# Will this change to a Trainium2 kernel pass its check?

The kernel runs 4 model parts in a row (aimv2, gmlpb, mamba370, rnnt) on the 8 cores of one Trainium2 chip. It is written with Tile and Bass and kept as a source tree under src/, which a build step joins into one file. The check builds it, runs it in the instruction-level simulator with the race detector on, and compares the outputs with a reference. The source before the change passes.

## The change

~~~diff
--- a/src/aimv2/attention.py
+++ b/src/aimv2/attention.py
@@ -43,8 +43,8 @@
         self.env.nc.tensor.transpose(out=self.back, in_=self.o[:], identity=self.env.consts.ident[:])
     def emit(self):
         self.env.nc.scalar.copy(out=self.out, in_=self.back.rearrange("p (c n) -> p c n", c=self.out.shape[1]))
-def pipelined(env, qkv, mix, tiles):
-    blocks = [Block(env, qkv, mix, i, 3 * (n % 2), (6, 7)) for n, i in enumerate(tiles)]
+def pipelined(env, qkv, jobs):
+    blocks = [Block(env, qkv, mix, i, 3 * (n % 2), (6, 7)) for n, (mix, i) in enumerate(jobs)]
     for b in blocks[:2]:
         b.scores()
         b.top_of_row()
@@ -64,8 +64,10 @@
         if n:
             blocks[n - 1].emit()
         b.divide()
+        yield n
     b.turn_back(b.ps[1])
     b.emit()
+    yield n + 1
 def in_background(env, qkv, mix, tiles):
     for i in tiles:
         b = Block(env, qkv, mix, i, 4, (7, 7))
--- a/src/aimv2/mlp.py
+++ b/src/aimv2/mlp.py
@@ -1,6 +1,6 @@
 from src.aimv2.config import DK, GROUP, HT, LOADS
 from src.common.env import ACT, ALU
-from src.common.tables import EXP_TANH, use
+from src.common.tables import EXP_TANH, LOG_EXP, use
 N = 96
 def silu_times(env, out, tmp, gate, up):
     nc = env.nc
@@ -35,7 +35,9 @@
                     w, m = self.w[m0 + i]
                     for k in range(DK):
                         nc.tensor.matmul(ps[:, j, i, :], w[:, j, k, 128 * m : 128 * m + 128], h2[:, k, :], start=k == 0, stop=k == DK - 1)
+            env.background("c", 1)
             silu_times(env, self.hid[:, m0 : m0 + GROUP, :], env.tile("act_ab")[:], ps[:, 0], ps[:, 1])
+        use(env, LOG_EXP)
         for _ in self.project(0, 3):
             pass
         return self.y0T
--- a/src/aimv2/mlp_tp.py
+++ b/src/aimv2/mlp_tp.py
@@ -30,7 +30,7 @@
                         yield
             silu_times(env, hid[:n, m, :], env.tile("act_c")[:n], *(p[:n].rearrange("p r c -> p (r c)") for p in ps))
             yield
-        banks, part = env.banks([5, 6]), env.tile("part_c")
+        banks, part = env.banks([4, 5]), env.tile("part_c")
         for d in range(DK):
             ps = banks.tile([128, CORES, C])
             for m, (_, n) in enumerate(TP_TILES):
--- a/src/aimv2/norm_in.py
+++ b/src/aimv2/norm_in.py
@@ -39,24 +39,23 @@
         for j, ps in enumerate(self.ps):
             at = 128 * (2 * pair + j)
             self.env.nc.vector.tensor_copy(out=self.qkv.hT[:, :, at : at + 128], in_=ps[:])
-    def run(self):
+    def run(self, before_last):
         env, qkv, pairs = self.env, self.qkv, TILES // 2
         use(env, LOG_EXP)
-        warm(env, 14)
+        warm(env, 11)
         for n in range(pairs):
             self.squares(n)
-            qkv.store()
             if n:
                 self.store(n - 1)
             self.scale(n)
             self.turn()
-            if n == 1:
+            if n == 0:
                 qkv.fold()
-            if n < 2:
-                warm(env, 5)
+            if n < 3:
+                warm(env, (6, 11, 4)[n])
             qkv.after_pair(n - 1)
+        before_last()
         self.store(pairs - 1)
-        qkv.store()
         qkv.after_pair(pairs - 1)
         qkv.store()
 def own_x(env, part):
--- a/src/aimv2/oproj.py
+++ b/src/aimv2/oproj.py
@@ -1,22 +1,26 @@
 from src.aimv2.config import D, DK, HEADS, PARTS
-from src.common.env import ALU
-from src.common.norms import rms_scale
+from src.common.env import ACT, ALU
+from src.common.norms import rsqrt
 def oproj(env, part, w_o, got, xT, vec, banks, rms_bank):
     nc, n = env.nc, PARTS[part][0]
     x2, xg, sq, rs, h2 = (env.tile(f"{k}_{part}") for k in ("x2", "xg", "sq", "rs", "h2"))
-    first = None
-    for bank, d0 in zip(banks, (0, DK // 2)):
-        ps = env.bank(bank, [128, DK // 2, n])
-        for d in range(DK // 2):
-            at = 128 * (d0 + d)
+    total, half, first = env.bank(rms_bank, [128, n]), DK // 2, None
+    for j in range(2):
+        ps, cut = env.bank(banks[j], [128, half, n]), slice(half * j, half * j + half)
+        for d in range(half):
+            at = 128 * (half * j + d)
             for k in range(HEADS):
                 nc.tensor.matmul(ps[:, d, :], w_o[:, k, at : at + 128], got[:, k, :], start=k == 0, stop=k == HEADS - 1)
-        cut = slice(d0, d0 + DK // 2)
         ins = nc.vector.tensor_tensor(out=x2[:, cut], in0=ps[:], in1=xT[:, cut], op=ALU.add)
         first = first or ins
+        nc.scalar.activation(out=sq[:, cut], in_=x2[:, cut], func=ACT.Square)
+        for d in range(half * j, half * j + half):
+            nc.vector.tensor_scalar(out=xg[:, d, :], in0=x2[:, d, :], scalar1=vec.col("g_m", d), scalar2=None, op0=ALU.mult)
     for d in range(DK):
-        nc.vector.tensor_scalar(out=xg[:, d, :], in0=x2[:, d, :], scalar1=vec.col("g_m", d), scalar2=None, op0=ALU.mult)
-    rms_scale(env, env.bank(rms_bank, [128, n])[:], sq[:], rs[:], x2[:], DK, D)
-    nc.vector.tensor_tensor(out=h2[:], in0=xg[:], in1=rs[:].unsqueeze(1).to_broadcast([128, DK, n]), op=ALU.mult)
+        nc.tensor.matmul(total[:], env.consts.ones[:], sq[:, d, :], start=d == 0, stop=d == DK - 1)
+    rsqrt(env, rs[:], total[:], 1.0 / D)
+    for j in range(2):
+        cut = slice(half * j, half * j + half)
+        nc.vector.tensor_tensor(out=h2[:, cut], in0=xg[:, cut], in1=rs[:].unsqueeze(1).to_broadcast([128, half, n]), op=ALU.mult)
     return x2, h2, first
 
--- a/src/aimv2/plan.py
+++ b/src/aimv2/plan.py
@@ -9,45 +9,45 @@
         "g_a16": Buf([128, DK], BF16, "start", "a_norm"),
         "g_a": Buf([128, DK], F32, "start", "a_norm"),
         "x_rs": Buf([128, 2], F32, "start", "a_norm", 4),
-        "hT": Buf([128, DK, T], BF16, "a_norm", "a_oproj"),
-        "w_qkv": Buf([128, 3, DK, E], BF16, "start", "a_oproj"),
-        "qT": Buf([128, T], BF16, "a_qkv", "m_in"),
-        "kT": Buf([128, T], BF16, "a_qkv", "m_in"),
-        "v": Buf([128, TILES, E], BF16, "a_qkv", "m_in"),
-        "att_p": Buf([128, T], BF16, "a_att", "m_in", 2),
-        "att_pt": Buf([128, TILES, 128], BF16, "a_att", "m_in", 2),
-        "att_s": Buf([128, 4], F32, "a_att", "m_in", 4),
-        "att_o": Buf([128, E], BF16, "a_att", "m_in", 2),
-        "w_o": Buf([128, HEADS, 1024], BF16, "a_norm", "m_in"),
+        "hT": Buf([128, DK, T], BF16, "a_norm", "a_att"),
+        "w_qkv": Buf([128, 3, DK, E], BF16, "start", "a_att"),
+        "qT": Buf([128, T], BF16, "a_qkv", "g_in"),
+        "kT": Buf([128, T], BF16, "a_qkv", "g_in"),
+        "v": Buf([128, TILES, E], BF16, "a_qkv", "g_in"),
+        "att_p": Buf([128, T], BF16, "a_att", "g_in", 2),
+        "att_pt": Buf([128, TILES, 128], BF16, "a_att", "g_in", 2),
+        "att_s": Buf([128, 4], F32, "a_att", "g_in", 4),
+        "att_o": Buf([128, E], BF16, "a_att", "g_in", 2),
+        "w_o": Buf([128, HEADS, 1024], BF16, "a_norm", "g_spat"),
         "w_dn0": Buf([128, HT, 512], BF16, "a_qkv", "a_mlp"),
         "w_dn1": Buf([128, HT, 512], BF16, "m_out", "end"),
         "hid_ab": Buf([128, HT, 96], BF16, "a_mlp", "end"),
         "act_ab": Buf([128, 2, 96], F32, "a_mlp", "a_mlp", 3),
-        "w_guC": Buf([128, 2, DK, 352], BF16, "m_mix", "r_mlp"),
-        "w_dnC": Buf([128, 3, 1024], BF16, "m_mix", "end"),
-        "h2_c_all": Buf([128, DK, 512], BF16, "m_mix", "r_mlp"),
-        "act_c": Buf([128, 512], F32, "r_rec", "end", 2),
-        "hid_c": Buf([128, 3, 512], BF16, "r_in", "end"),
-        "part_c": Buf([128, 8, DK, 64], BF16, "r_mlp", "end"),
-        "sums_c": Buf([128, 8, DK, 64], BF16, "r_mlp", "end"),
+        "w_guC": Buf([128, 2, DK, 352], BF16, "g_out", "r_mlp"),
+        "w_dnC": Buf([128, 3, 1024], BF16, "g_out", "end"),
+        "h2_c_all": Buf([128, DK, 512], BF16, "g_out", "r_mlp"),
+        "act_c": Buf([128, 512], F32, "m_in", "end", 2),
+        "hid_c": Buf([128, 3, 512], BF16, "m_in", "end"),
+        "part_c": Buf([128, 8, DK, 64], BF16, "r_in", "end"),
+        "sums_c": Buf([128, 8, DK, 64], BF16, "r_rec", "end"),
     }
     for i, (_, n) in enumerate(LOADS):
         b[f"w_gu{i}"] = Buf([128, 2, DK, 128 * n], BF16, "a_norm", "a_mlp")
-    for part, att, o, up, end in (("ab", "a_att", "a_oproj", "a_mlp", "end"), ("c", "a_oproj", "m_in", "m_mix", "end")):
+    for part, att, o, up, end in (("ab", "a_att", "a_oproj", "a_mlp", "end"), ("c", "a_att", "g_in", "m_in", "end")):
         n = PARTS[part][0]
         b |= {
             f"x_own_{part}": Buf([n, 1024], BF16, "a_norm", "a_att"),
-            f"xT_{part}": Buf([128, DK, n], BF16, "a_att", up),
+            f"xT_{part}": Buf([128, DK, n], BF16, "a_norm" if part == "ab" else "a_att", up),
             f"mix_{part}": Buf([128, HEADS, n], BF16, att, up),
-            f"got_{part}": Buf([128, HEADS, n], BF16, o, up),
+            f"got_{part}": Buf([128, HEADS, n], BF16, "start" if part == "ab" else o, up),
             f"x2_{part}": Buf([128, DK, n], F32, o, end),
             f"xg_{part}": Buf([128, DK, n], BF16, o, up),
             f"sq_{part}": Buf([128, DK, n], BF16, o, up),
             f"rs_{part}": Buf([128, n], F32, o, up),
             f"h2_{part}": Buf([128, DK, n], BF16, o, up),
-            f"y0T_{part}": Buf([128, DK, n], BF16, "a_mlp" if part == "ab" else "r_mlp", end),
+            f"y0T_{part}": Buf([128, DK, n], BF16, "a_mlp" if part == "ab" else "r_rec", end),
         }
         for half in range(2):
             b[f"y0_{part}{half}"] = Buf([n, 512], BF16, "g_in" if part == "ab" else "r_in", "end")
-    return b | vectors.bufs("aimv2", 8, "start", "a_att", "m_in")
+    return b | vectors.bufs("aimv2", 8, "start", "a_att", "g_in")
 
--- a/src/aimv2/qkv.py
+++ b/src/aimv2/qkv.py
@@ -12,9 +12,9 @@
         self.gain16, self.gain = self.env.tile("g_a16"), self.env.tile("g_a")
         self.env.stream.load(self.gain16[:], self.env.ins["aimv2_g_a"].rearrange("(p k) -> p k", k=DK))
     def fold(self):
-        self.env.nc.vector.tensor_copy(out=self.gain[:], in_=self.gain16[:])
+        self.env.nc.gpsimd.tensor_copy(out=self.gain[:], in_=self.gain16[:])
         for k in range(DK):
-            self.env.nc.vector.tensor_scalar(out=self.w[:, :, k, :], in0=self.w[:, :, k, :], scalar1=self.gain[:, k : k + 1], scalar2=None, op0=ALU.mult)
+            self.env.nc.gpsimd.tensor_scalar(out=self.w[:, :, k, :], in0=self.w[:, :, k, :], scalar1=self.gain[:, k : k + 1], scalar2=None, op0=ALU.mult)
     def project(self, j, t0, n):
         nc, ps, dst = self.env.nc, self.banks.tile([128, 512]), (self.qT, self.kT)[j]
         for k in range(DK):
@@ -43,9 +43,8 @@
         self.banks = self.env.banks([6, 7])
         for tiles in (range(4), range(4, 8), range(8, 10)):
             self.value(tiles)
-        self.project(0, 512, 256)
+        self.project(0, 512, 512)
         self.store()
-    def query_c(self):
-        self.project(0, 768, 512)
+        self.project(0, 1024, 256)
         self.store()
 
--- a/src/aimv2/stages.py
+++ b/src/aimv2/stages.py
@@ -21,28 +21,27 @@
         for key, tiles in (("k", (2, 3)), ("q", (4, 5)), ("v", (6, 7, 8, 9))):
             qkv.load(key)
             norm.load(tiles)
-        self.vec.load()
         env.load_pid()
         own = {"ab": own_x(env, "ab")}
+        self.vec.load()
         self.mlp.load_up(0, 1)
-        self.w_o, self.mix = env.tile("w_o"), env.tile("mix_ab")
+        self.w_o, self.got, self.mix = env.tile("w_o"), env.tile("got_ab"), {p: env.tile(f"mix_{p}") for p in PARTS}
         env.stream.load(self.w_o[:], env.ins["aimv2_w_o"].rearrange("(k p) d -> p k d", p=128))
         own["c"] = own_x(env, "c")
-        self.mlp.load_up(1, 3)
-        norm.run()
-        pipelined(env, qkv, self.mix, PARTS["ab"][1])
-        self.vec.turn(7)
-        self.xT = {"ab": own_xT(env, "ab", own["ab"], 6), "c": own_xT(env, "c", own["c"], 7)}
+        self.mlp.load_up(1, 5)
+        self.xT = {}
+        norm.run(lambda: self.xT.update(ab=own_xT(env, "ab", own["ab"], 6)))
+        for n in pipelined(env, qkv, [(self.mix["ab"], i) for i in range(6)] + [(self.mix["c"], i) for i in (6, 7)]):
+            if n == 6:
+                exchange(env, [(self.got[:], self.mix["ab"][:])], rearrange="R p S k -> S p R k")
+        self.xT["c"] = own_xT(env, "c", own["c"], 3)
+        self.vec.turn(4)
     def cross(self):
-        env, got = self.env, self.env.tile("got_ab")
-        exchange(env, [(got[:], self.mix[:])], rearrange="R p S k -> S p R k")
-        self.qkv.query_c()
-        mix_c = env.tile("mix_c")
-        env.background.add("c", in_background(env, self.qkv, mix_c, PARTS["c"][1]))
-        env.background.add("c", self.rest_of_c(mix_c))
-        env.background("c", 3)
-        self.x2, self.h2, first = oproj(env, "ab", self.w_o, got, self.xT["ab"], self.vec, [0, 1], 2)
+        env = self.env
+        self.x2, self.h2, first = oproj(env, "ab", self.w_o, self.got, self.xT["ab"], self.vec, [0, 1], 2)
         env.stream.hold(first)
+        env.background.add("c", in_background(env, self.qkv, self.mix["c"], (8, 9)))
+        env.background.add("c", self.rest_of_c())
     def feed_forward(self):
         env = self.env
         env.y0T = self.mlp.run(self.h2, self.x2)
@@ -56,9 +55,9 @@
         yield from self.mlp.project(1, 7)
         send(env, "ab", rows(env, "ab", env.y0T, 1, 7), 1, "bg")
         yield
-    def rest_of_c(self, mix):
+    def rest_of_c(self):
         env, got = self.env, self.env.tile("got_c")
-        exchange(env, [(got[:], mix[:])], "bg", rearrange="R p S k -> S p R k")
+        exchange(env, [(got[:], self.mix["c"][:])], "bg", rearrange="R p S k -> S p R k")
         yield
         x2, h2, _ = oproj(env, "c", self.w_o, got, self.xT["c"], self.vec, [4, 5], 6)
         yield
--- a/src/mamba370/conv.py
+++ b/src/mamba370/conv.py
@@ -2,7 +2,7 @@
 from src.common.tables import SILU, use
 from src.mamba370.config import T, TAPS
 def conv(env, prm, u, c):
-    nc, ps = env.nc, env.bank(4 + c % 2, [128, T])
+    nc, ps = env.nc, env.bank(6 + c % 2, [128, T])
     use(env, SILU)
     for j in range(TAPS):
         nc.tensor.matmul(ps[:], prm.diag[:, c, j, :], u[:, c, j : j + T], start=j == 0, stop=j == TAPS - 1)
--- a/src/mamba370/plan.py
+++ b/src/mamba370/plan.py
@@ -13,7 +13,7 @@
         "m_heads": Buf([128, 3, MYH], F32, "g_in", "m_mix"),
         "m_small": Buf([128, 3, MYH], BF16, "g_in", "m_in"),
         "m_skip": Buf([128, 2, 128], BF16, "g_in", "m_mix"),
-        "m_w_o": Buf([128, INNER // 128, OUT], BF16, "g_in", "r_rec"),
+        "m_w_o": Buf([128, INNER // 128, OUT], BF16, "g_spat", "r_rec"),
         "m_junk": Buf([64, 512], BF16, "m_in", "m_in"),
         "m_rs": Buf([64, 1], F32, "m_in", "m_in"),
         "m_h_rows": Buf([64, 512], BF16, "m_in", "m_in"),
--- a/src/rnnt/plan.py
+++ b/src/rnnt/plan.py
@@ -3,15 +3,15 @@
 from src.rnnt.config import D, DK, HID, HT, SEQS, STEPS, T
 def bufs():
     b = vectors.bufs("rnnt", 32, "g_in", "r_in", "end")
-    for key, k, n, born, dies in (("w_in", DK, 1536, "g_in", "r_in"), ("w_back", DK, 1536, "g_in", "r_rec"), ("w_o", DK, D, "m_out", "end"), ("w_mup", DK, HID, "m_out", "end"), ("w_mdown", HT, D, "m_out", "end")):
+    for key, k, n, born, dies in (("w_in", DK, 1536, "g_out", "r_in"), ("w_back", DK, 1536, "g_out", "r_rec"), ("w_o", DK, D, "m_out", "end"), ("w_mup", DK, HID, "m_out", "end"), ("w_mdown", HT, D, "m_out", "end")):
         b[f"r_{key}"] = Buf([128, k, n], BF16, born, dies)
     for key in ("state", "r", "z", "n", "d"):
         b[f"r_{key}"] = Buf([128, DK, SEQS], F32, "r_rec", "r_rec", 2)
     for gate in "rz":
         b[f"r_drive_{gate}"] = Buf([128, 2, STEPS, DK, SEQS], BF16, "r_in", "r_rec")
     return b | {
-        "r_h0": Buf([SEQS, D], BF16, "g_in", "r_in"),
-        "r_b_in": Buf([1, 1536], BF16, "g_in", "r_in"),
+        "r_h0": Buf([SEQS, D], BF16, "g_out", "r_in"),
+        "r_b_in": Buf([1, 1536], BF16, "g_out", "r_in"),
         "r_h0T": Buf([128, DK, SEQS], BF16, "r_in", "r_rec"),
         "r_trail": Buf([128, DK, STEPS, SEQS], BF16, "r_rec", "end"),
         "r_x": Buf([128, DK, T], F32, "r_mlp", "end"),
--- a/src/schedule.py
+++ b/src/schedule.py
@@ -5,6 +5,7 @@
 from src.common.background import Background
 from src.common.env import Env
 from src.common.stream import Stream
+from src.common.warm import warm
 from src.gmlpb import plan as gmlpb_plan
 from src.gmlpb.stages import Gmlpb
 from src.mamba370 import plan as mamba_plan
@@ -24,36 +25,37 @@
             aimv2, gmlpb, mamba, rnnt = Aimv2(env), Gmlpb(env), Mamba(env), Rnnt(env)
             aimv2.attend()
             aimv2.cross()
-            aimv2.mlp.load_up(3, 6)
+            aimv2.mlp.load_up(5, 6)
             gmlpb.prm.load()
             gmlpb.prm.load_pos()
             aimv2.mlp.load_down(0)
             aimv2.feed_forward()
             mamba.prm.load()
             gmlpb.prm.load_out()
-            rnnt.prm.load()
             gmlpb.enter(aimv2.first_rows)
-            bg("c", 5)
+            bg("c", 1)
+            warm(env, 10, 0)
             gmlpb.project()
             bg.add("m", mamba.prm.prepare())
-            bg("c", 5)
             bg("m", 4)
+            bg("c", 1)
             gmlpb.spatial()
-            mamba.prm.load_out(0, 6)
+            mamba.prm.load_out(0, 8)
             bg.finish("m")
-            bg("c", 5)
             gmlpb.finish()
+            rnnt.prm.load()
             mamba.enter()
-            bg("c", 4)
+            bg("c", 1)
+            warm(env, 10, 0)
             mamba.scan()
-            mamba.prm.load_out(6, 16)
+            mamba.prm.load_out(8, 16)
             for _ in mamba.prm.prepare_out():
                 pass
-            bg("c", 1)
+            bg("c", 12)
             mamba.finish()
             rnnt.prm.fetch("w_o", "w_mup", "w_mdown")
             aimv2.mlp.load_down(1)
-            bg("c", 1)
+            bg("c", 3)
             bg.add("y2", mamba.rest())
             rnnt.recur()
             rnnt.finish()
~~~

## Review

The diff turns pipelined into a generator while mix_c, banks 3 to 7 and the plan lifetimes move. The first hunk lies in src/aimv2/attention.py. Which PSUM banks and SBUF tiles does each Block use, and what does the background attention use?

~~~text
$ cat -n src/aimv2/attention.py | sed -n '1,80p'
1	from src.aimv2.config import CHUNKS, E, T, TILES
2	from src.common.arena import BF16, F32
3	from src.common.env import ACT, ALU, AX
4	from src.common.tokens import A, B0, C0
5	HALF = TILES // 2
6	def owner_view(mix, tile):
7	    t0 = 128 * tile
8	    n, col, t0 = (64, 0, t0) if t0 < B0 else (32, A, t0 - B0) if t0 < C0 else (64, 0, t0 - C0)
9	    return mix[:, t0 // n : (t0 + 128) // n, col : col + n]
10	class Block:
11	    def __init__(self, env, qkv, mix, i, s_bank, t_banks):
12	        self.env, self.qkv, self.i, self.out = env, qkv, i, owner_view(mix, i)
13	        self.s_bank, self.t_banks = s_bank, t_banks
14	    def scores(self):
15	        env, nc, qkv = self.env, self.env.nc, self.qkv
16	        self.s, st = env.bank(self.s_bank, [128, 1536]), env.tile("att_s")
17	        self.bias, self.total, self.inv = (st[:, j : j + 1] for j in range(3))
18	        for t0, n in CHUNKS:
19	            nc.tensor.matmul(self.s[:, t0 : t0 + n], qkv.qT[:, 128 * self.i : 128 * self.i + 128], qkv.kT[:, t0 : t0 + n], start=True, stop=True)
20	    def top_of_row(self):
21	        self.env.nc.vector.tensor_reduce(out=self.bias, in_=self.s[:, :T], axis=AX.X, op=ALU.max, negate=True)
22	    def exp(self):
23	        self.p, self.pt = self.env.tile("att_p"), self.env.tile("att_pt")
24	        self.env.nc.scalar.activation(out=self.p[:], in_=self.s[:, :T], func=ACT.Exp, bias=self.bias, accum_out=self.total)
25	    def turn(self):
26	        nc, self.ps = self.env.nc, [self.env.bank(b, [128, 8, 128], BF16) for b in self.t_banks]
27	        for h, ps in enumerate(self.ps):
28	            for j in range(HALF):
29	                nc.tensor.transpose(out=ps[:, j, :], in_=self.p[:, 128 * (HALF * h + j) : 128 * (HALF * h + j + 1)], identity=self.env.consts.ident[:])
30	            nc.vector.tensor_copy(out=self.pt[:, HALF * h : HALF * h + HALF, :], in_=ps[:, :HALF, :])
31	    def values(self):
32	        nc = self.env.nc
33	        self.acc = self.ps[1][:, HALF : HALF + 2, :].rearrange("p a b -> p (a b)").bitcast(F32)
34	        for j in range(TILES):
35	            nc.tensor.matmul(self.acc, self.pt[:, j, :], self.qkv.v[:, j, :], start=j == 0, stop=j == TILES - 1)
36	    def inverse(self):
37	        self.env.nc.vector.reciprocal(out=self.inv, in_=self.total)
38	    def divide(self):
39	        self.o = self.env.tile("att_o")
40	        self.env.nc.scalar.activation(out=self.o[:], in_=self.acc, func=ACT.Copy, scale=self.inv)
41	    def turn_back(self, bank):
42	        self.back = bank[:, HALF + 2, :]
43	        self.env.nc.tensor.transpose(out=self.back, in_=self.o[:], identity=self.env.consts.ident[:])
44	    def emit(self):
45	        self.env.nc.scalar.copy(out=self.out, in_=self.back.rearrange("p (c n) -> p c n", c=self.out.shape[1]))
46	def pipelined(env, qkv, mix, tiles):
47	    blocks = [Block(env, qkv, mix, i, 3 * (n % 2), (6, 7)) for n, i in enumerate(tiles)]
48	    for b in blocks[:2]:
49	        b.scores()
50	        b.top_of_row()
51	    blocks[0].exp()
52	    qkv.finish()
53	    for n, b in enumerate(blocks):
54	        if n + 1 < len(blocks):
55	            blocks[n + 1].exp()
56	        b.turn()
57	        if n:
58	            blocks[n - 1].turn_back(b.ps[0])
59	        if n + 2 < len(blocks):
60	            blocks[n + 2].scores()
61	            blocks[n + 2].top_of_row()
62	        b.values()
63	        b.inverse()
64	        if n:
65	            blocks[n - 1].emit()
66	        b.divide()
67	    b.turn_back(b.ps[1])
68	    b.emit()
69	def in_background(env, qkv, mix, tiles):
70	    for i in tiles:
71	        b = Block(env, qkv, mix, i, 4, (7, 7))
72	        b.scores()
73	        b.top_of_row()
74	        yield
75	        b.exp()
76	        yield
77	        b.turn()
78	        yield
79	        b.values()
80	        b.inverse()
~~~

Block.scores takes three banks from s_bank at line 16; the pipelined blocks use 0 to 2 or 3 to 5 plus 6 and 7, the background ones 4 to 6 plus 7. The moved background steps could now share banks with the foreground. How does src/aimv2/stages.py order own_xT, the two exchanges and the steps of c?

~~~text
$ cat -n src/aimv2/stages.py | sed -n '1,80p'
1	from src.aimv2.attention import in_background, pipelined
2	from src.aimv2.config import PARTS
3	from src.aimv2.emit import rows, send
4	from src.aimv2.mlp import Mlp
5	from src.aimv2.mlp_tp import MlpTp
6	from src.aimv2.norm_in import NormIn, own_x, own_xT
7	from src.aimv2.oproj import oproj
8	from src.aimv2.qkv import Qkv
9	from src.common.exchange import exchange
10	from src.common.vectors import Vectors
11	class Aimv2:
12	    def __init__(self, env):
13	        self.env, ins = env, env.ins
14	        self.vec = Vectors(env, "aimv2", [("g_m", ins["aimv2_g_m"], 128)])
15	        self.qkv, self.mlp = Qkv(env), Mlp(env)
16	    def attend(self):
17	        env, qkv = self.env, self.qkv
18	        norm = NormIn(env, qkv)
19	        norm.load([0, 1])
20	        qkv.load_gain()
21	        for key, tiles in (("k", (2, 3)), ("q", (4, 5)), ("v", (6, 7, 8, 9))):
22	            qkv.load(key)
23	            norm.load(tiles)
24	        self.vec.load()
25	        env.load_pid()
26	        own = {"ab": own_x(env, "ab")}
27	        self.mlp.load_up(0, 1)
28	        self.w_o, self.mix = env.tile("w_o"), env.tile("mix_ab")
29	        env.stream.load(self.w_o[:], env.ins["aimv2_w_o"].rearrange("(k p) d -> p k d", p=128))
30	        own["c"] = own_x(env, "c")
31	        self.mlp.load_up(1, 3)
32	        norm.run()
33	        pipelined(env, qkv, self.mix, PARTS["ab"][1])
34	        self.vec.turn(7)
35	        self.xT = {"ab": own_xT(env, "ab", own["ab"], 6), "c": own_xT(env, "c", own["c"], 7)}
36	    def cross(self):
37	        env, got = self.env, self.env.tile("got_ab")
38	        exchange(env, [(got[:], self.mix[:])], rearrange="R p S k -> S p R k")
39	        self.qkv.query_c()
40	        mix_c = env.tile("mix_c")
41	        env.background.add("c", in_background(env, self.qkv, mix_c, PARTS["c"][1]))
42	        env.background.add("c", self.rest_of_c(mix_c))
43	        env.background("c", 3)
44	        self.x2, self.h2, first = oproj(env, "ab", self.w_o, got, self.xT["ab"], self.vec, [0, 1], 2)
45	        env.stream.hold(first)
46	    def feed_forward(self):
47	        env = self.env
48	        env.y0T = self.mlp.run(self.h2, self.x2)
49	    def first_rows(self):
50	        self.env.y0_rows = rows(self.env, "ab", self.env.y0T, 0, 3)
51	        self.env.background.add("rest", self.rest())
52	    def rest(self):
53	        env = self.env
54	        send(env, "ab", env.y0_rows, 0, "bg")
55	        yield
56	        yield from self.mlp.project(1, 7)
57	        send(env, "ab", rows(env, "ab", env.y0T, 1, 7), 1, "bg")
58	        yield
59	    def rest_of_c(self, mix):
60	        env, got = self.env, self.env.tile("got_c")
61	        exchange(env, [(got[:], mix[:])], "bg", rearrange="R p S k -> S p R k")
62	        yield
63	        x2, h2, _ = oproj(env, "c", self.w_o, got, self.xT["c"], self.vec, [4, 5], 6)
64	        yield
65	        self.tp = MlpTp(env)
66	        self.tp.load()
67	        yield from self.tp.run(x2, h2)
68	        for half in range(2):
69	            send(env, "c", rows(env, "c", self.tp.y0T, half, 5), half, "bg")
70	            yield
~~~

The conv hunk moves to banks 6 and 7 while tile lifetimes are shifted. src/common/arena.py is imported by attention.py at line 2. How are SBUF tiles and PSUM banks placed?

~~~text
$ cat -n src/common/arena.py | sed -n '1,80p'
1	from dataclasses import dataclass
2	from math import prod
3	from concourse import mybir
4	BF16, F32 = mybir.dt.bfloat16, mybir.dt.float32
5	LIMIT, BANK = 206 * 1024, 2048
6	@dataclass
7	class Buf:
8	    shape: list
9	    dtype: object
10	    born: str
11	    dies: str
12	    slots: int = 1
13	    @property
14	    def bytes(self):
15	        size = prod(self.shape[1:]) * (2 if self.dtype == BF16 else 4)
16	        return (size + 31) // 32 * 32 * self.slots
17	def place(bufs, stages):
18	    at, done = {}, []
19	    for name, b in sorted(bufs.items(), key=lambda kv: (-kv[1].bytes, kv[0])):
20	        lo, hi = stages.index(b.born), stages.index(b.dies)
21	        assert lo <= hi, name
22	        off = 0
23	        for o, size, l, h in sorted(done):
24	            if l <= hi and lo <= h and o < off + b.bytes and off < o + size:
25	                off = o + size
26	        at[name] = off
27	        done.append((off, b.bytes, lo, hi))
28	    top = max(o + s for o, s, _, _ in done)
29	    assert top <= LIMIT, f"SBUF plan needs {top} of {LIMIT} bytes"
30	    return at
31	class Arena:
32	    def __init__(self, env, stages, bufs):
33	        self.bufs, self.at, self.count = bufs, place(bufs, stages), {}
34	        self.sbuf, self.psum = env.pool("arena"), env.psum_pool("banks")
35	    def tile(self, name, shape=None):
36	        b, n = self.bufs[name], self.count.get(name, 0)
37	        self.count[name] = n + 1
38	        off = self.at[name] + b.bytes // b.slots * (n % b.slots)
39	        return self.sbuf.tile(list(shape or b.shape), b.dtype, offset=off, name=f"{name}_{n}")
40	    def bank(self, i, shape, dtype=F32):
41	        n = self.count[i] = self.count.get(i, 0) + 1
42	        return self.psum.tile(list(shape), dtype, offset=BANK * i, name=f"bank{i}_{n}")
43	class Banks:
44	    def __init__(self, arena, banks):
45	        self.arena, self.banks, self.n = arena, list(banks), 0
46	    def tile(self, shape, dtype=F32):
47	        self.n += 1
48	        return self.arena.bank(self.banks[(self.n - 1) % len(self.banks)], shape, dtype)
~~~

Arena.bank makes a fresh psum.tile at offset 2048*i, so a newer tile on one of banks 4 to 7 lies at the same offset as an older one; mix tiles are made in attend before norm.run. Open hazards: unfinished c work across conv on banks 6 and 7, the mlp_tp banks 4 and 5, early mix_c and got_ab, shorter lifetimes. Where do the steps of c fall in src/schedule.py?

~~~text
$ cat -n src/schedule.py | sed -n '1,75p'
1	from concourse import mybir
2	from src.aimv2 import plan as aimv2_plan
3	from src.aimv2.stages import Aimv2
4	from src.common import consts, vectors
5	from src.common.background import Background
6	from src.common.env import Env
7	from src.common.stream import Stream
8	from src.gmlpb import plan as gmlpb_plan
9	from src.gmlpb.stages import Gmlpb
10	from src.mamba370 import plan as mamba_plan
11	from src.mamba370.stages import Mamba
12	from src.rnnt import plan as rnnt_plan
13	from src.rnnt.stages import Rnnt
14	E = mybir.EngineType
15	STAGES = "start a_norm a_qkv a_att a_oproj a_mlp g_in g_spat g_out m_in m_mix m_out r_in r_rec r_mlp end".split()
16	def run(tc, ins, outs):
17	    bufs = consts.BUFS | aimv2_plan.bufs() | gmlpb_plan.bufs() | mamba_plan.bufs() | rnnt_plan.bufs()
18	    with Env(tc, ins, outs, STAGES, bufs) as env:
19	        env.stream, env.background = Stream(env), Background()
20	        bg = env.background
21	        with tc.manual_schedule(engines={E.PE, E.Activation, E.DVE, E.SP}):
22	            vectors.clear_rows(env, ("aimv2", "gmlpb", "mamba", "rnnt"))
23	            env.consts = consts.Consts(env)
24	            aimv2, gmlpb, mamba, rnnt = Aimv2(env), Gmlpb(env), Mamba(env), Rnnt(env)
25	            aimv2.attend()
26	            aimv2.cross()
27	            aimv2.mlp.load_up(3, 6)
28	            gmlpb.prm.load()
29	            gmlpb.prm.load_pos()
30	            aimv2.mlp.load_down(0)
31	            aimv2.feed_forward()
32	            mamba.prm.load()
33	            gmlpb.prm.load_out()
34	            rnnt.prm.load()
35	            gmlpb.enter(aimv2.first_rows)
36	            bg("c", 5)
37	            gmlpb.project()
38	            bg.add("m", mamba.prm.prepare())
39	            bg("c", 5)
40	            bg("m", 4)
41	            gmlpb.spatial()
42	            mamba.prm.load_out(0, 6)
43	            bg.finish("m")
44	            bg("c", 5)
45	            gmlpb.finish()
46	            mamba.enter()
47	            bg("c", 4)
48	            mamba.scan()
49	            mamba.prm.load_out(6, 16)
50	            for _ in mamba.prm.prepare_out():
51	                pass
52	            bg("c", 1)
53	            mamba.finish()
54	            rnnt.prm.fetch("w_o", "w_mup", "w_mdown")
55	            aimv2.mlp.load_down(1)
56	            bg("c", 1)
57	            bg.add("y2", mamba.rest())
58	            rnnt.recur()
59	            rnnt.finish()
60	            gmlpb.emit()
61	            for name in ("rest", "c"):
62	                bg.finish(name)
~~~

The stages file showed rest_of_c queued behind in_background on chain c, with the output projection on banks 4, 5 and 6. The mlp.py hunk puts a step of c between the matmuls and silu_times. How many times does that loop run, and on which banks?

~~~text
$ cat -n src/aimv2/mlp.py | sed -n '1,65p'
1	from src.aimv2.config import DK, GROUP, HT, LOADS
2	from src.common.env import ACT, ALU
3	from src.common.tables import EXP_TANH, use
4	N = 96
5	def silu_times(env, out, tmp, gate, up):
6	    nc = env.nc
7	    nc.scalar.activation(out=tmp, in_=gate, func=ACT.Tanh, scale=0.5)
8	    nc.vector.scalar_tensor_tensor(out=tmp, in0=tmp, scalar=1.0, in1=gate, op0=ALU.add, op1=ALU.mult)
9	    nc.vector.scalar_tensor_tensor(out=out, in0=tmp, scalar=0.5, in1=up, op0=ALU.mult, op1=ALU.mult)
10	class Mlp:
11	    def __init__(self, env):
12	        self.env, self.w, self.down = env, [], {}
13	    def load_up(self, first, last):
14	        env = self.env
15	        src = [env.ins[f"aimv2_w_{n}"].rearrange("(k p) h -> p k h", p=128) for n in ("gate", "up")]
16	        for i in range(first, last):
17	            m0, n = LOADS[i]
18	            w = env.tile(f"w_gu{i}")
19	            for j in range(2):
20	                env.stream.load(w[:, j], src[j][:, :, 128 * m0 : 128 * (m0 + n)])
21	            self.w += [(w, m) for m in range(n)]
22	    def load_down(self, half):
23	        w = self.down[half] = self.env.tile(f"w_dn{half}")
24	        src = self.env.ins["aimv2_w_down"].rearrange("(h p) d -> p h d", p=128)
25	        for h0 in range(0, HT, 11):
26	            self.env.stream.load(w[:, h0 : h0 + 11, :], src[:, h0 : h0 + 11, 512 * half : 512 * half + 512])
27	    def run(self, h2, x2):
28	        env, nc, banks = self.env, self.env.nc, self.env.banks([0, 1, 2])
29	        self.hid, self.y0T, self.x2 = env.tile("hid_ab"), env.tile("y0T_ab"), x2
30	        use(env, EXP_TANH)
31	        for m0 in range(0, HT, GROUP):
32	            ps = banks.tile([128, 2, GROUP, N])
33	            for j in range(2):
34	                for i in range(GROUP):
35	                    w, m = self.w[m0 + i]
36	                    for k in range(DK):
37	                        nc.tensor.matmul(ps[:, j, i, :], w[:, j, k, 128 * m : 128 * m + 128], h2[:, k, :], start=k == 0, stop=k == DK - 1)
38	            silu_times(env, self.hid[:, m0 : m0 + GROUP, :], env.tile("act_ab")[:], ps[:, 0], ps[:, 1])
39	        for _ in self.project(0, 3):
40	            pass
41	        return self.y0T
42	    def project(self, half, bank):
43	        nc, acc = self.env.nc, self.env.bank(bank, [128, 4, N])
44	        for m in range(HT):
45	            for d in range(4):
46	                nc.tensor.matmul(acc[:, d, :], self.down[half][:, m, 128 * d : 128 * d + 128], self.hid[:, m, :], start=m == 0 and d == 0, stop=m == HT - 1 and d == 3)
47	            if m == HT // 2:
48	                yield
49	        cut = slice(4 * half, 4 * half + 4)
50	        nc.vector.tensor_tensor(out=self.y0T[:, cut], in0=acc[:], in1=self.x2[:, cut], op=ALU.add)
51	        yield
~~~

The attention file was read up to line 80, which left the end of in_background open. Which lines of src/ take banks, yield, step a background chain, or set the groups and loads?

~~~text
$ grep -rnE 'yield|\bbanks?\(|conv\(|^(GROUP|LOADS|HT|TP_TILES|PARTS|CHUNKS)' src
src/aimv2/stages.py:55:        yield
src/aimv2/stages.py:56:        yield from self.mlp.project(1, 7)
src/aimv2/stages.py:58:        yield
src/aimv2/stages.py:62:        yield
src/aimv2/stages.py:64:        yield
src/aimv2/stages.py:67:        yield from self.tp.run(x2, h2)
src/aimv2/stages.py:70:            yield
src/aimv2/config.py:6:CHUNKS = [(0, 512), (512, 512), (1024, 256)]
src/aimv2/config.py:8:PARTS = {"ab": (A + B, range(0, 6)), "c": (C, range(6, 10))}
src/aimv2/config.py:9:TP_TILES = [(0, 128), (128, 128), (256, 96)]
src/aimv2/config.py:10:GROUP = 2
src/aimv2/config.py:11:LOADS = [(0, 4), (4, 4), (8, 4), (12, 4), (16, 4), (20, 2)]
src/aimv2/norm_in.py:12:        self.env, self.qkv, self.banks = env, qkv, env.banks([0, 1])
src/aimv2/norm_in.py:69:    ps = env.bank(bank, [128, DK, rows], BF16)
src/aimv2/mlp.py:28:        env, nc, banks = self.env, self.env.nc, self.env.banks([0, 1, 2])
src/aimv2/mlp.py:43:        nc, acc = self.env.nc, self.env.bank(bank, [128, 4, N])
src/aimv2/mlp.py:48:                yield
src/aimv2/mlp.py:51:        yield
src/aimv2/mlp_tp.py:22:        yield
src/aimv2/mlp_tp.py:25:            ps = [env.bank(b, [128, CORES, C]) for b in (4, 5)]
src/aimv2/mlp_tp.py:30:                        yield
src/aimv2/mlp_tp.py:32:            yield
src/aimv2/mlp_tp.py:33:        banks, part = env.banks([5, 6]), env.tile("part_c")
src/aimv2/mlp_tp.py:39:            yield
src/aimv2/mlp_tp.py:42:        yield
src/aimv2/mlp_tp.py:43:        ps = env.bank(4, [128, DK, C])
src/aimv2/mlp_tp.py:47:        yield
src/aimv2/attention.py:16:        self.s, st = env.bank(self.s_bank, [128, 1536]), env.tile("att_s")
src/aimv2/attention.py:26:        nc, self.ps = self.env.nc, [self.env.bank(b, [128, 8, 128], BF16) for b in self.t_banks]
src/aimv2/attention.py:74:        yield
src/aimv2/attention.py:76:        yield
src/aimv2/attention.py:78:        yield
src/aimv2/attention.py:82:        yield
src/aimv2/attention.py:85:        yield
src/aimv2/qkv.py:8:        self.banks = env.banks([2, 3, 4, 5])
src/aimv2/qkv.py:43:        self.banks = self.env.banks([6, 7])
src/aimv2/emit.py:7:    ps, y = env.bank(bank, [n, 4, 128], BF16), env.tile(f"y0_{part}{half}")
src/aimv2/oproj.py:9:        ps = env.bank(bank, [128, DK // 2, n])
src/aimv2/oproj.py:19:    rms_scale(env, env.bank(rms_bank, [128, n])[:], sq[:], rs[:], x2[:], DK, D)
src/common/warm.py:2:    ps = env.bank(bank, [128, 512])
(85 lines in all)
~~~

Yields at lines 74, 76, 78, 82 and 85 give five stops per tile, so ten for tiles 8 and 9. The loop over HT in GROUP steps decides whether they fit. The list was cut at forty lines. Which lines of src/mamba370 take banks or step chains?

~~~text
$ grep -rnE '\.banks?\(|background\(|conv\(|turn\(|def run|def scan|def enter|rows\(|send\(|warm\(' src/mamba370
src/mamba370/params.py:36:        vec.turn(3)
src/mamba370/stages.py:13:    def enter(self):
src/mamba370/stages.py:19:    def scan(self):
src/mamba370/stages.py:30:            conv(env, prm, p.u, c)
src/mamba370/mix.py:14:            ps, n = self.env.bank(6 + b % 2, [128, T]), T - 128 * b
src/mamba370/mix.py:23:            ps = self.env.bank(6 + b % 2, [128, 2, 128], BF16)
src/mamba370/mix.py:42:        accs = [env.bank(c, [128, T]) for c in range(2)]
src/mamba370/norm_in.py:14:        ps, t = env.bank(bank, [128, DK, A], BF16), env.tile(name)
src/mamba370/decay.py:10:        ps = self.env.bank(0, [128, TILES, MYH])
src/mamba370/decay.py:16:        nc, ps = self.env.nc, self.env.bank(bank, [128, T])
src/mamba370/project.py:7:        self.env, self.prm, self.h, self.banks = env, prm, h_all, env.banks([1, 2, 3])
src/mamba370/project.py:11:        nc, ps, c0 = self.env.nc, self.env.bank(0, [128, TILES, MYH]), COLS["dt"][0]
src/mamba370/conv.py:4:def conv(env, prm, u, c):
src/mamba370/conv.py:5:    nc, ps = env.nc, env.bank(4 + c % 2, [128, T])
src/mamba370/emit.py:6:    nc, ps, y = env.nc, env.bank(7, [A, OUT // 128, 128], BF16), env.tile("y2")
src/mamba370/emit.py:10:    to_output(env, "y2", y, seq_rows(env.outs[2]), "bg")
src/mamba370/out.py:21:        rms_scale(env, env.bank(0, [128, A])[:], sq[:], self.rs[:], self.flat, KT, INNER)
src/mamba370/out.py:23:        nc, ps, y = self.env.nc, self.env.bank(1 if j == 0 else 7, [128, DK, A]), self.env.tile("m_y")
~~~

The earlier grep over src pointed to yields at lines 22 to 47 of src/aimv2/mlp_tp.py and to banks 4, 5 and 6 there; the hunk moves the banks of line 33 to 4 and 5. Where does a yield leave a bank or an SBUF tile live, and which tiles are made in which step?

~~~text
$ cat -n src/aimv2/mlp_tp.py | sed -n '1,50p'
1	from concourse import bass
2	from src.aimv2.config import DK, TP, TP_TILES
3	from src.aimv2.mlp import silu_times
4	from src.common.env import ALU
5	from src.common.exchange import exchange
6	from src.common.tokens import C, CORES
7	class MlpTp:
8	    def __init__(self, env):
9	        self.env = env
10	    def load(self):
11	        env, ins = self.env, self.env.ins
12	        self.w, self.w_dn = env.tile("w_guC"), env.tile("w_dnC")
13	        for j, key in enumerate(("gate", "up")):
14	            env.stream.load(self.w[:, j], ins[f"aimv2_w_{key}"][:, bass.ds(env.pid * TP, TP)].rearrange("(k p) h -> p k h", p=128))
15	        for m, (h0, n) in enumerate(TP_TILES):
16	            env.stream.load(self.w_dn[:n, m, :], ins["aimv2_w_down"][bass.ds(env.pid * TP + h0, n), :])
17	    def run(self, x2, h2):
18	        env, nc = self.env, self.env.nc
19	        h_all = env.tile("h2_c_all")
20	        flat = h_all[:].rearrange("p a b -> p (a b)").rearrange("p (r k n) -> p r k n", r=CORES, k=DK)
21	        exchange(env, [(flat, h2[:])], "bg", repeat="R p k n -> S p R k n")
22	        yield
23	        hid = env.tile("hid_c")
24	        for m, (h0, n) in enumerate(TP_TILES):
25	            ps = [env.bank(b, [128, CORES, C]) for b in (4, 5)]
26	            for j in range(2):
27	                for k in range(DK):
28	                    nc.tensor.matmul(ps[j][:n], self.w[:, j, k, h0 : h0 + n], flat[:, :, k, :], start=k == 0, stop=k == DK - 1)
29	                    if k % 4 == 3:
30	                        yield
31	            silu_times(env, hid[:n, m, :], env.tile("act_c")[:n], *(p[:n].rearrange("p r c -> p (r c)") for p in ps))
32	            yield
33	        banks, part = env.banks([5, 6]), env.tile("part_c")
34	        for d in range(DK):
35	            ps = banks.tile([128, CORES, C])
36	            for m, (_, n) in enumerate(TP_TILES):
37	                nc.tensor.matmul(ps[:], self.w_dn[:n, m, 128 * d : 128 * d + 128], hid[:n, m, :], start=m == 0, stop=m == 2)
38	            nc.scalar.copy(out=part[:, :, d, :], in_=ps[:])
39	            yield
40	        sums, self.y0T = env.tile("sums_c"), env.tile("y0T_c")
41	        exchange(env, [(sums[:], part[:])], "bg", rearrange="R p S d n -> S p R d n")
42	        yield
43	        ps = env.bank(4, [128, DK, C])
44	        for r in range(CORES):
45	            nc.tensor.matmul(ps[:], env.consts.ident[:], sums[:, r], start=r == 0, stop=r == CORES - 1)
46	        nc.vector.tensor_tensor(out=self.y0T[:], in0=ps[:], in1=x2[:], op=ALU.add)
47	        yield
~~~

MlpTp.run keeps banks 4 and 5 live across the line 30 yields, and mamba mix.py shares banks 6 and 7. HT spans 22 tiles in LOADS, so the loop makes 22/2 = 11 steps against ten attention stops. Does the end of one generator use up a step or run on into rest_of_c?

~~~text
$ cat -n src/common/background.py | sed -n '1,40p'
1	class Background:
2	    def __init__(self):
3	        self.chains = {}
4	    def add(self, name, gen):
5	        self.chains.setdefault(name, []).append(gen)
6	    def __call__(self, name, n=1):
7	        chain = self.chains.get(name, [])
8	        while n and chain:
9	            try:
10	                next(chain[0])
11	                n -= 1
12	            except StopIteration:
13	                chain.pop(0)
14	    def finish(self, name):
15	        self(name, 10**6)
~~~

With 11 steps in the MLP loop, got_c, planned from g_in, could be made while the a_mlp tiles are still in use. This follows from the plan hunk. Which tiles of src/gmlpb are planned, with what shapes and lifetimes?

~~~text
$ grep -rnE 'Buf\(|^STAGES|, slots|for key, k, n|^[A-Z_, ]+ = ' src/gmlpb
src/gmlpb/config.py:1:T, D, DK = 768, 512, 4
src/gmlpb/config.py:2:HALF, MY, P = 1536, 192, 96
src/gmlpb/config.py:3:TILES = T // 128
src/gmlpb/config.py:4:EPS = 1e-05
src/gmlpb/plan.py:4:N = 96
src/gmlpb/plan.py:7:        "g_w_raw": Buf([128, DK, 2, MY], BF16, "a_oproj", "g_in"),
src/gmlpb/plan.py:8:        "g_w_in": Buf([128, DK, 2, MY], BF16, "g_in", "g_spat"),
src/gmlpb/plan.py:9:        "g_b_a": Buf([128, DK], BF16, "g_in", "g_in"),
src/gmlpb/plan.py:10:        "g_b_row": Buf([1, MY], BF16, "a_oproj", "g_in"),
src/gmlpb/plan.py:11:        "g_b_u": Buf([P, 2], F32, "g_in", "g_spat"),
src/gmlpb/plan.py:12:        "g_b_side": Buf([1, MY], BF16, "g_in", "g_spat"),
src/gmlpb/plan.py:13:        "g_gain": Buf([128, 2, MY], BF16, "a_oproj", "g_spat"),
src/gmlpb/plan.py:14:        "g_b_pos": Buf([1, T], BF16, "a_oproj", "g_spat"),
src/gmlpb/plan.py:15:        "g_wp": Buf([128, TILES, T], BF16, "a_oproj", "g_in"),
src/gmlpb/plan.py:16:        "g_w_posT": Buf([128, TILES, T], BF16, "g_in", "g_spat"),
src/gmlpb/plan.py:17:        "g_w_out": Buf([P, 16, D], BF16, "g_in", "g_out"),
src/gmlpb/plan.py:18:        "g_b_out": Buf([128, D], BF16, "g_in", "g_out"),
src/gmlpb/plan.py:19:        "g_ln_c": Buf([128, DK, N], BF16, "g_in", "g_in"),
src/gmlpb/plan.py:20:        "g_ln_sq": Buf([128, DK, N], BF16, "g_in", "g_in"),
src/gmlpb/plan.py:21:        "g_ln_rs": Buf([128, N], F32, "g_in", "g_in"),
src/gmlpb/plan.py:22:        "g_h": Buf([128, DK, N], BF16, "g_in", "g_in"),
src/gmlpb/plan.py:23:        "g_h_all": Buf([128, 8, DK, N], BF16, "g_in", "g_spat"),
src/gmlpb/plan.py:24:        "g_h_nat": Buf([128, DK, T], BF16, "g_in", "g_in"),
src/gmlpb/plan.py:25:        "g_side": Buf([128, TILES, MY], BF16, "g_in", "g_spat"),
src/gmlpb/plan.py:26:        "g_st": Buf([128, TILES, 6], F32, "g_in", "g_in"),
src/gmlpb/plan.py:27:        "g_st_all": Buf([128, 8, TILES * 6], F32, "g_in", "g_spat"),
src/gmlpb/plan.py:28:        "g_u": Buf([P, 2, 8, N], BF16, "g_in", "g_spat"),
src/gmlpb/plan.py:29:        "g_mv": Buf([128, TILES, 2], F32, "g_spat", "g_spat"),
src/gmlpb/plan.py:30:        "g_rs": Buf([128, TILES], F32, "g_spat", "g_spat"),
src/gmlpb/plan.py:31:        "g_nrm": Buf([128, TILES, MY], BF16, "g_spat", "g_spat"),
src/gmlpb/plan.py:32:        "g_prod": Buf([P, 2, 8, N], BF16, "g_spat", "g_out"),
src/gmlpb/plan.py:33:        "g_got": Buf([P, 8, 2, N], BF16, "g_spat", "g_out"),
src/gmlpb/plan.py:34:        "g_base": Buf([N, D], F32, "g_spat", "g_out"),
src/gmlpb/plan.py:35:        "y1": Buf([N, D], BF16, "g_out", "r_rec"),
src/gmlpb/out.py:4:N = A + B
~~~

Background skips a finished generator without using a step, so the ten stops and the exchange of got_c fill the 11 MLP steps; step 12 is oproj, 13 the loads before gmlpb.spatial, 14 stops inside MlpTp. got_c and w_guC appear before their planned stage. stages.py imports src/common/exchange.py: what guards a destination against writes from other cores?

~~~text
$ cat -n src/common/exchange.py | sed -n '1,60p'
1	from src.common.arena import BF16
2	from src.common.tokens import CORES
3	GROUP = [list(range(CORES))]
4	def exchange(env, moves, stream=None, **pattern):
5	    dsts = [d for d, _ in moves]
6	    with env.tc.collective(replica_groups=GROUP, shared_outs=dsts, sems=1, stream=stream) as cc:
7	        inc = sum(cc.remote_dma_broadcast_einops(d, s, remote_sem=cc.sems[0], **pattern) for d, s in moves)
8	        cc.wait_inc(cc.sems[0], inc, acquire=dsts)
9	def to_output(env, name, rows, moves, stream=None):
10	    n, d = rows.shape
11	    got = env.nc.dram_tensor(f"{name}_got", [n, CORES, d], BF16)
12	    exchange(env, [(got[:, :, :], rows[:])], stream, repeat="R p d -> S p R d")
13	    for cut, out in moves:
14	        env.nc.sync.dma_start(out=out, in_=got[cut, :, :])
~~~

Exchange opens one collective with shared_outs and waits on its own semaphore; these lines do not show the peer handshake. Step 14 leaves MlpTp bank 4 open before mamba.scan, and decay.py line 16 takes a bank by parameter. Which banks do decay and the mix receive?

~~~text
$ grep -rnE 'bank|conv\(|[dD]ecay|def |background|turn|, [3-7]\)' src/mamba370
src/mamba370/params.py:7:    def __init__(self, env):
src/mamba370/params.py:9:    def load(self):
src/mamba370/params.py:27:    def load_out(self, first, last):
src/mamba370/params.py:33:    def prepare(self):
src/mamba370/params.py:36:        vec.turn(3)
src/mamba370/params.py:52:    def small(self):
src/mamba370/params.py:61:    def prepare_out(self):
src/mamba370/stages.py:3:from src.mamba370.decay import Decay
src/mamba370/stages.py:11:    def __init__(self, env):
src/mamba370/stages.py:13:    def enter(self):
src/mamba370/stages.py:19:    def scan(self):
src/mamba370/stages.py:23:        for c in (2, 3):
src/mamba370/stages.py:25:        d = Decay(env, prm, p.dt)
src/mamba370/stages.py:30:            conv(env, prm, p.u, c)
src/mamba370/stages.py:33:        for c in (4, 5):
src/mamba370/stages.py:40:    def finish(self):
src/mamba370/stages.py:45:    def rest(self):
src/mamba370/mix.py:7:    def __init__(self, env, prm, proj, decay):
src/mamba370/mix.py:8:        self.env, self.prm, self.proj, self.decay = env, prm, proj, decay
src/mamba370/mix.py:11:    def pairs(self):
src/mamba370/mix.py:14:            ps, n = self.env.bank(6 + b % 2, [128, T]), T - 128 * b
src/mamba370/mix.py:20:    def values(self):
src/mamba370/mix.py:23:            ps = self.env.bank(6 + b % 2, [128, 2, 128], BF16)
src/mamba370/mix.py:28:    def fade(self, h, bank):
src/mamba370/mix.py:29:        env, nc, minus = self.env, self.env.nc, self.decay.minus_run
src/mamba370/mix.py:30:        run, arg, fade = self.decay.along(h, bank), env.tile("m_arg"), env.tile("m_fade")
src/mamba370/mix.py:39:        return fade
src/mamba370/mix.py:40:    def heads(self):
src/mamba370/mix.py:42:        accs = [env.bank(c, [128, T]) for c in range(2)]
src/mamba370/config.py:4:COLS = {"val": (0, 256), "pg": (256, 256), "gate": (512, 256), "dt": (768, 4)}
src/mamba370/norm_in.py:6:def norm_in(env):
src/mamba370/norm_in.py:13:    for bank, name, src in ((1, "m_h", h[:]), (2, "m_y1T", y1)):
src/mamba370/norm_in.py:14:        ps, t = env.bank(bank, [128, DK, A], BF16), env.tile(name)
src/mamba370/norm_in.py:20:    return outs
src/mamba370/decay.py:3:class Decay:
src/mamba370/decay.py:4:    def __init__(self, env, prm, dt):
src/mamba370/decay.py:8:    def by_row(self):
src/mamba370/decay.py:10:        ps = self.env.bank(0, [128, TILES, MYH])
src/mamba370/decay.py:15:    def along(self, h, bank):
src/mamba370/decay.py:16:        nc, ps = self.env.nc, self.env.bank(bank, [128, T])
(62 lines in all)
~~~

The grep gave mix.py banks 6 and 7, accumulators on 0 and 1, Decay.by_row on 0; the bank that fade passes to along was not shown. Conv is called in scan, after the ten attention stops have run. Open: that fade bank, the placement of got_c, w_guC and early mix_c, the lib handshake, and the removed qkv.store steps. What does the check return?

## Verdict

1. The change moves query tiles 6 and 7 of part c into the pipeline, runs tiles 8 and 9 during the MLP, and shifts banks and lifetimes.
2. The greatest risk is PSUM. Background scores cover banks 4 to 6 across yields (attention.py:16, 71-76), and conv now takes 6 or 7. Formerly 22 steps preceded scan and four background tiles gave 20 stops. Now two tiles give ten, and mlp.py:31 with 22 tiles in pairs gives 11 steps, on banks 0 to 2. background.py:8-13 uses no step for a finished generator. Attention and the exchange of got_c thus end inside the MLP, and conv meets no live scores.
3. Step 12 is oproj, 13 loads MlpTp, and 14 stops at mlp_tp.py:30 with bank 4 live across scan. Conv on 6 and 7 avoids it; mix.py uses 6, 7, 0 and 1, project.py 0 to 3. The bank given to Decay.along was not read: open, likely not 4 or 5.
4. got_c appears in a_mlp and w_guC before spatial, earlier than the plan says; mix_c is made before norm.run. Tiles at one offset likely wait for the older one's release. The offsets were not computed: open, likely harmless.
5. The peer handshake behind shared_outs and the fewer qkv.store steps were not read: open.
6. No hazard worked through fires; the open ones weigh less than the closed bank risk, so passing is likely.

Forecast: passes.

## The check

~~~text
tile_stack_aimv2_gmlpb_mamba370_rnnt.py: 50 modules, 1547 lines
Relative error of output 0 in the simulator: 3.546e-03
Relative error of output 1 in the simulator: 5.558e-03
Relative error of output 2 in the simulator: 7.279e-03
Relative error of output 3 in the simulator: 8.578e-03
1 passed
~~~

## What the pass rests on

The changed kernel passed. The order that conv on banks 6 and 7 protects is the one that step 14 leaves open on bank 4. When does a tile at an overlapping offset get its slot?

~~~text
$ grep -rnE 'waiting for tile slot|[Rr]eleased? .*(tile|slot)|overlap.*(tile|offset)|offset.*overlap' lib/concourse
(library or docs, not printed)
~~~

The previous results show mlp_tp.py stopping at step 14 with bank 4 live. The diff changes conv.py at its bank line, and stages.py line 30 calls it in scan. Which conv instructions use the bank, and on which engines?

~~~text
$ cat -n src/mamba370/conv.py | sed -n '1,20p'
1	from src.common.env import ACT
2	from src.common.tables import SILU, use
3	from src.mamba370.config import T, TAPS
4	def conv(env, prm, u, c):
5	    nc, ps = env.nc, env.bank(6 + c % 2, [128, T])
6	    use(env, SILU)
7	    for j in range(TAPS):
8	        nc.tensor.matmul(ps[:], prm.diag[:, c, j, :], u[:, c, j : j + T], start=j == 0, stop=j == TAPS - 1)
9	    nc.scalar.activation(out=u[:, c, 3:], in_=ps[:], func=ACT.Silu)
~~~

The mamba grep showed conv called at line 30 of src/mamba370/stages.py inside scan. Is conv called there without a step of chain c between it and the stop of MlpTp?

~~~text
$ cat -n src/mamba370/stages.py | sed -n '10,50p'
10	class Mamba:
11	    def __init__(self, env):
12	        self.env, self.prm = env, Params(env)
13	    def enter(self):
14	        env = self.env
15	        h, y1T = norm_in(env)
16	        self.h_all, self.y1T_all = env.tile("m_h_all"), env.tile("m_y1T_all")
17	        exchange(env, [(self.h_all[:], h[:])], repeat="R p k n -> S p R k n")
18	        exchange(env, [(self.y1T_all[:], y1T[:])], repeat="R p k n -> S p R k n")
19	    def scan(self):
20	        env, prm = self.env, self.prm
21	        p = Project(env, prm, self.h_all)
22	        p.step_sizes()
23	        for c in (2, 3):
24	            p.channels(c)
25	        d = Decay(env, prm, p.dt)
26	        for c in (0, 1):
27	            p.channels(c)
28	        d.by_row()
29	        for c in (2, 3, 0, 1):
30	            conv(env, prm, p.u, c)
31	        m = Mix(env, prm, p, d)
32	        m.pairs()
33	        for c in (4, 5):
34	            p.channels(c)
35	        m.values()
36	        self.x = own_tokens(env, self.y1T_all)
37	        m.heads()
38	        self.got = env.tile("m_got")
39	        exchange(env, [(self.got[:], m.send[:])], rearrange="R p c S n -> S p R c n")
40	    def finish(self):
41	        self.out = OutProj(self.env, self.prm, self.got, self.x)
42	        for _ in self.out.half(0):
43	            pass
44	        self.env.y2T = self.out.y2T
45	    def rest(self):
46	        yield from self.out.half(1)
47	        emit(self.env, self.env.y2T)
48	        yield
~~~

The lib grep did not state the slot rule. conv.py:5 picks the bank and stages.py:29-30 calls it four times without a step of c; the bank of fade stayed unshown. Does moving conv back to banks 4 and 5 stop the kernel?

Step 14 of chain c stops at mlp_tp.py:30 with the gate and up tiles on banks 4 and 5, and silu_times reads both only in steps after mamba.scan. Conv on banks 6 and 7 keeps scan off them. On banks 4 and 5 the conv matmuls that take bank 4 need a slot whose release follows that silu_times, and it needs PE matmuls standing behind the conv ones in the manual order. The tile slots should then wait on each other when the kernel is built.

~~~diff
--- a/src/mamba370/conv.py
+++ b/src/mamba370/conv.py
@@ -2,7 +2,7 @@
 from src.common.tables import SILU, use
 from src.mamba370.config import T, TAPS
 def conv(env, prm, u, c):
-    nc, ps = env.nc, env.bank(6 + c % 2, [128, T])
+    nc, ps = env.nc, env.bank(4 + c % 2, [128, T])
     use(env, SILU)
     for j in range(TAPS):
         nc.tensor.matmul(ps[:], prm.diag[:, c, j, :], u[:, c, j : j + T], start=j == 0, stop=j == TAPS - 1)
~~~

Deadlock at the build: Tile's scheduler likely reports the conv tile on bank 4 waiting for a slot held by the MlpTp tile, whose remaining matmuls stand behind it on PE. The cores should never run.

~~~text
tile_stack_aimv2_gmlpb_mamba370_rnnt.py: 50 modules, 1547 lines
E   concourse.bass_interp.DeadlockException: Deadlock detected!
E   Tile bank4_7_2203 (needed by I-2205, InstMatmult from src/mamba370/conv.py:8) is waiting for a slot of tag 'offset=8192 bytes=2048 bufs=1 align_bytes=32' of pool 'banks' (bufs=1); all of that tag's slots are held by bank4_6_2103.
E   Tile m_got_0_2385 (needed by I-2386, InstRemoteDMABroadcastHostgenTriggerAnt from src/common/exchange.py:6) is waiting for a slot of tag 'offset=158848 bytes=2048 bufs=1 align_bytes=32' of pool 'arena' (bufs=1); live tiles on the bytes of that tag's free slots: m_diag_0_1906.
E   If the tiles on a line above must be live at the same time, raise bufs= for their tag or give some of them another tag.
E   If tiles on the same bytes must be live at the same time, give one of them other bytes, for example with offset= or a larger ring window.
Core 0 deadlocked waiting for tile slot bank4_7_2203 (space=PSUM, bytes=262144, tag=Some("offset=8192 bytes=2048 bufs=1 align_bytes=32_banks_98")) in I-2205
Core 0 deadlocked waiting for tile slot m_got_0_2385 (space=SB, bytes=262144, tag=Some("offset=158848 bytes=2048 bufs=1 align_bytes=32_arena_95")) in I-2386
(cores stuck: [0]; every core's waits and its program are in check.log)
1 failed
~~~

## Why

Chain c reaches its fourteenth step before mamba.scan and stops at line 30 of src/aimv2/mlp_tp.py; silu_times has still to read the gate and up tiles on banks 4 and 5, after PE matmuls written later than scan. In scan, src/mamba370/conv.py takes banks 6 and 7, and the check passed. With only conv moved back to banks 4 and 5, the build deadlocked: bank4_7_2203, needed by the matmul at conv.py:8, waited for the slot held by bank4_6_2103. The runs do not isolate the early got_c, w_guC and mix_c tiles, the exchange handshake or the removed qkv.store steps. What failed was conv with a bank that a paused MlpTp step still held, under a written PE order; what held was conv on banks that no such step held.

Read before the verdict: src/aimv2/attention.py:1-80, src/aimv2/stages.py:1-80, src/common/arena.py:1-80, src/schedule.py:1-75, src/aimv2/mlp.py:1-65, src/aimv2/mlp_tp.py:1-50, src/common/background.py:1-40, src/common/exchange.py:1-60.
